# Will this change to a Trainium2 kernel pass its check?

The kernel runs 3 model parts in a row (falcon, hunyuan, whisper) on the 8 cores of one Trainium2 chip. It is written with Tile and Bass and kept as a source tree under src/, which a build step joins into one file. The check builds it, runs it in the instruction-level simulator with the race detector on, and compares the outputs with a reference. The source before the change passes.

## The change

~~~diff
--- a/src/common/layout.py
+++ b/src/common/layout.py
@@ -69,7 +69,7 @@
     ahead=(2, 0, 1), memT=(0, 1), kv=(2, 3, 4), kv_late=(6, 7),
     x=(5, 6), gram=(7,),
     cqrows=(0,), cqgb=(5,), cq=(7,), cqT=(7,), cqcT=(5,),
-    cs=(0, 3), PT=(0, 1, 3, 4), norm=(0,), co=(2,), coc=(5,),
+    cs=(0, 3), PT=(0, 3, 1, 4), norm=(0,), co=(2,), coc=(5,),
     upgb=(4,), x2t=(7,), up=(0, 1, 2, 3, 4), dn=(7, 5, 0), ln3=(6,), red=(4,),
 )
 def _apart(what, spans):
--- a/src/whisper/plan.py
+++ b/src/whisper/plan.py
@@ -98,8 +98,8 @@
     gather_mixC(k)
     k.res1 = residual(k, k.xb, 4, 0, "res1")
     run("K10 K11 K20 K21")
-    run("M0 norms")
-    o_projection(k, lambda: run("T30 T31"), lambda: run("T40 K30"), lambda: run("K31"))
+    run("M0 norms v_bias")
+    o_projection(k, lambda: run("T30 T31 V00 V01"), lambda: run("T40 K30"), lambda: run("K31"))
 def to_cross_mix(k, down):
     bg, run = k.bg, k.bg.run
     down.settle()
@@ -116,7 +116,7 @@
     step()
     run("T50 T51")
     step()
-    run("v_bias K50 K51")
+    run("V10 V11 K50 K51")
     step()
     run("M4")
     bg.settle()
@@ -124,8 +124,8 @@
     down.deliver(2)
     now, k.later = down_weights(k)
     bg.loads += now
-    cross_q(k, lambda: run("V00"))
-    run("V01 V10")
+    cross_q(k, lambda: run("V20"))
+    run("V21")
     swap_cq(k)
     cross_q_tiles(k)
     bg.settle()
@@ -153,12 +153,11 @@
     cross_exp(k, 1)
     k.nc.scalar.preload_act_table_set("gelu_apprx_tanh_and_others")
     value(4, load=False)
-    cross_transpose(k, 0, 0)
-    cross_transpose(k, 0, 1)
     cross_norm(k, 0)
     value(5, load=False)
-    cross_transpose(k, 1, 0)
-    cross_transpose(k, 1, 1)
+    for g in range(2):
+        for j in range(2):
+            cross_transpose(k, j, g)
     cross_norm(k, 1)
     cross_mix(k, [(0, f) for f in range(6)] + [(1, f) for f in range(5)])
     cross_spread(k)
~~~

## Review

The diff reorders PT banks in src/common/layout.py and moves v_bias, V00, V01, V10, V11, V20, V21 between steps in src/whisper/plan.py. Around the hunks of the plan, in what order do the named background steps run before and after the change, and who else runs between them?

~~~text
$ cat -n src/whisper/plan.py | sed -n '75,154p'
75	    run("D30")
76	    self_scores(k, 0)
77	    self_scores(k, 1)
78	    evacuate_v(k)
79	    run("D31 D32")
80	    self_softmax(k, 0)
81	    self_softmax(k, 1)
82	    k.bg.settle()
83	    down.send(3)
84	    self_mix_transpose(k, (0, 1))
85	    self_mix(k, (0, 1))
86	    gather_mixO(k)
87	    row_tables(k)
88	    late_constants(k)
89	    down.finish(1)
90	    run("D40 D41")
91	    self_transposes_c(k)
92	    run("D42")
93	    self_scores(k, 2)
94	    run("k_bias own K00 K01")
95	    self_softmax(k, 2)
96	    self_mix_transpose(k, (2,))
97	    self_mix(k, (2,))
98	    gather_mixC(k)
99	    k.res1 = residual(k, k.xb, 4, 0, "res1")
100	    run("K10 K11 K20 K21")
101	    run("M0 norms")
102	    o_projection(k, lambda: run("T30 T31"), lambda: run("T40 K30"), lambda: run("K31"))
103	def to_cross_mix(k, down):
104	    bg, run = k.bg, k.bg.run
105	    down.settle()
106	    down.send(4)
107	    bg.loads += up_weights(k)
108	    steps = [*down.steps(2), *down.steps(3)]
109	    step = lambda: steps.pop(0)()
110	    run("T41")
111	    fold_cq(k)
112	    run("M2 K40")
113	    swap_k(k, 0, 4)
114	    run("K41")
115	    spread_cq(k)
116	    step()
117	    run("T50 T51")
118	    step()
119	    run("v_bias K50 K51")
120	    step()
121	    run("M4")
122	    bg.settle()
123	    swap_k(k, 4, 6)
124	    down.deliver(2)
125	    now, k.later = down_weights(k)
126	    bg.loads += now
127	    cross_q(k, lambda: run("V00"))
128	    run("V01 V10")
129	    swap_cq(k)
130	    cross_q_tiles(k)
131	    bg.settle()
132	    k.kv = "kv_late"
133	    k.res2 = residual(k, k.x1f, 5, 2, "res2", more=6)
134	    def value(f, load=True, swap=1):
135	        run(" ".join(unit for unit in ("V%d0" % f, "V%d1" % f) if unit in bg.units), load=load)
136	        bg.settle()
137	        if swap:
138	            swap_v(k, f + 1 - swap, f + 1)
139	    value(0, swap=0)
140	    step()
141	    value(1, swap=2)
142	    step()
143	    value(2)
144	    step()
145	    run("V30")
146	    cross_scores(k, 0)
147	    cross_max(k, 0)
148	    value(3)
149	    cross_qc_tile(k)
150	    cross_exp(k, 0)
151	    cross_scores(k, 1)
152	    cross_max(k, 1)
153	    cross_exp(k, 1)
154	    k.nc.scalar.preload_act_table_set("gelu_apprx_tanh_and_others")
~~~

Starting from the diff alone, the names that moved are v_bias, the V steps, cross_transpose and the PT bank row. Where does src/ define and use them, and which files hold the background runner that carries the step names?

~~~text
$ grep -rnE 'v_bias|"V|'"'"'V|"V\{|def cross_|PT\b|def run\b|def need|def v_' src
src/hunyuan/cross.py:84:def cross_scores(k, g):
src/hunyuan/cross.py:102:def cross_turn(k, g, p):
src/hunyuan/cross.py:110:def cross_values(k, g, pt):
src/hunyuan/ahead.py:16:    alloc_heads, alloc_norm, alloc_stats, ln_apply, qk_out, qk_turn, qkv_bias, qkv_matmul, rms_apply, rms_scale, rms_square,
src/hunyuan/ahead.py:57:    def run(name, steps, deps, prio):
src/hunyuan/ahead.py:104:    k.Vall = k.keep("Vall", [128, 8, 2, 2, E + 1], BF, "early")
src/hunyuan/ahead.py:168:            qkv_bias(k, tt, qk.tile, vv.tile, cell["z"])
src/hunyuan/context.py:3:from src.common.layout import EARLY, HUNYUAN, HUNYUAN_BANKS, HUNYUAN_KEPT
src/hunyuan/context.py:7:        memory = Memory(program.arena, HUNYUAN, HUNYUAN_KEPT, HUNYUAN_BANKS, early=EARLY)
src/hunyuan/qkv.py:49:def qkv_bias(k, tt, qk, vv, z):
src/hunyuan/qkv.py:82:    k.V = k.at("V", [128, NT, 2, E + 1], BF)
src/whisper/cross_attn.py:31:def cross_q(k, meanwhile):
src/whisper/cross_attn.py:53:def cross_q_tiles(k):
src/whisper/cross_attn.py:64:def cross_qc_tile(k):
src/whisper/cross_attn.py:72:def cross_scores(k, j):
src/whisper/cross_attn.py:78:        k.PT = k.keep("PT", [128, 12, 240], BF)
src/whisper/cross_attn.py:91:def cross_max(k, j):
src/whisper/cross_attn.py:96:def cross_exp(k, j):
src/whisper/cross_attn.py:104:def cross_transpose(k, j, g):
src/whisper/cross_attn.py:106:    pp = k.bank("PT", [128, 6, 120], BF)
src/whisper/cross_attn.py:108:    dst = k.PT[:, 6 * g : 6 * g + 6, 0:192].rearrange("p n (h t) -> p n h t", h=2)
src/whisper/cross_attn.py:115:        copy(nc, ACT, k.PT[:, 6 * g : 6 * g + 6, 192:240], pp[:, :, 2 * NB : 120])
src/whisper/cross_attn.py:117:def cross_norm(k, j):
src/whisper/cross_attn.py:131:def cross_spread(k):
src/whisper/cross_attn.py:139:def cross_mix(k, tiles, last=False):
src/whisper/cross_attn.py:152:        nc.tensor.matmul(k.oT[:], lhsT=o, rhs=k.PT[:, kt, 0 : 2 * T], **fl)
src/whisper/cross_attn.py:153:        nc.tensor.matmul(k.oC[:], lhsT=c, rhs=k.PT[:, kt, 2 * T : 240], **fl)
src/whisper/cross_attn.py:155:def cross_out(k):
src/whisper/plan.py:20:from src.whisper.vectors import constants, feature_columns, late_constants, more_constants, qkv_bias, row_tables
src/whisper/plan.py:57:    qkv_bias(k)
src/whisper/plan.py:119:    run("v_bias K50 K51")
src/whisper/plan.py:127:    cross_q(k, lambda: run("V00"))
src/whisper/plan.py:128:    run("V01 V10")
src/whisper/plan.py:135:        run(" ".join(unit for unit in ("V%d0" % f, "V%d1" % f) if unit in bg.units), load=load)
src/whisper/plan.py:145:    run("V30")
src/whisper/vectors.py:71:def qkv_bias(k):
src/whisper/vectors.py:113:    def v_bias():
src/whisper/vectors.py:118:    return k_bias, norms, own, v_bias
src/whisper/self_attn.py:101:    pp = k.bank("sPT", [T, n, T], BF)
src/whisper/self_attn.py:102:    k.sPT = k.keep("sPT" + tag, [T, n, T], BF)
(70 lines in all)
~~~

The plan shows V00 run inside cross_q and V01 V10 before swap_cq; the grep places cross_transpose at src/whisper/cross_attn.py:104 and cross_norm at 117. Does cross_norm read or write what cross_transpose uses, and is each (j, g) order safe for the PT banks and for k.PT?

~~~text
$ cat -n src/whisper/cross_attn.py | sed -n '1,80p'
1	import concourse.bass as bass
2	from src.common.base import ALU, BF, F32, NC, block
3	from src.common.evacuate import ACT, DVE, copy, hi_lo
4	from src.common.ordering import scoped
5	from src.common.softmax import exp_rows, row_max
6	from src.common.tensor import chain, turn
7	from src.whisper.config import CW, HF, NA, NB, SCALE, T, TC
8	from src.whisper.project import project_columns, token_stats
9	@scoped
10	def fold_cq(k):
11	    nc = k.nc
12	    rows = k.bank("cqrows", [2, CW], F32)
13	    k.w_cq.moving(nc, rows[:], lambda a: k.lnB[:, a, 0:2], last=False)
14	    k.last = nc.tensor.matmul(rows[:], lhsT=k.second[:], rhs=k.b_cq[:], start=False, stop=True)
15	    full = k.keep("cqrows", [2, CW])
16	    copy(nc, DVE, full[:], rows[:])
17	    k.cq_rows = k.keep("cqrows_hilo", [2, 2, CW], BF)
18	    hi_lo(nc, k.cq_rows[:, 0, :], k.cq_rows[:, 1, :], full[:])
19	    k.row_of = k.keep("row_of", [2, 2, T], BF)
20	    for n in range(2):
21	        nc.vector.tensor_copy(k.row_of[:, n, :], k.ident[0:2, n : n + 1].broadcast_to([2, T]))
22	@scoped
23	def spread_cq(k):
24	    nc = k.nc
25	    ps = k.bank("cqgb", [T, 2, CW], F32)
26	    for n in range(2):
27	        chain(nc, ps[:, n, :], [(k.row_of[:, n, :], k.cq_rows[:, part, :]) for part in range(2)])
28	    k.cq_gb = k.keep("cq_gb", [T, 2, CW])
29	    copy(nc, ACT, k.cq_gb[:], ps[:])
30	@scoped
31	def cross_q(k, meanwhile):
32	    nc = k.nc
33	    both = k.bank("cq", [T, CW + 2], F32)
34	    ps = both[:, 0:CW]
35	    k.w_cq.moving(nc, ps, lambda a: k.X1[:, a, :])
36	    meanwhile()
37	    nmean, rstd = token_stats(k, k.ST1, "ln2", both[:, CW:])
38	    tmp = k.keep("cq_tmp", [T, CW])
39	    nc.vector.scalar_tensor_tensor(
40	        out=tmp[:], in0=k.cq_gb[:, 0, :], scalar=nmean, in1=ps, op0=ALU.mult, op1=ALU.add
41	    )
42	    k.cq = k.keep("cq", [T, CW], BF)
43	    nc.vector.scalar_tensor_tensor(
44	        out=k.cq[:], in0=tmp[:], scalar=rstd, in1=k.cq_gb[:, 1, :], op0=ALU.mult, op1=ALU.add
45	    )
46	@scoped
47	def swap_cq(k):
48	    def moves(par):
49	        at = (128, 0)[par]
50	        return [(flip, [(k.cqc[:, 32 * par : 32 * par + 32], k.cq[:, at : at + 32])]) for flip in (1, 0)]
51	    k.exchange.pair(moves, "local")
52	@scoped
53	def cross_q_tiles(k):
54	    nc = k.nc
55	    pt = k.bank("cqT", [128, T], BF)
56	    turn(nc, [(pt[:], k.cq[:, bass.ds(k.o_at, 128)])], k.ident)
57	    for h in range(2):
58	        p = slice(64 * h, 64 * h + 64)
59	        copy(nc, DVE, k.QA[p, NA * h : NA * h + NA], pt[p, 0:NA])
60	    for h in range(2):
61	        p = slice(64 * h, 64 * h + 64)
62	        copy(nc, DVE, k.QB[p, NB * h : NB * h + NB], pt[p, NA:T])
63	@scoped
64	def cross_qc_tile(k):
65	    nc = k.nc
66	    ptc = k.bank("cqcT", [64, TC], F32)
67	    nc.tensor.matmul(
68	        ptc[:], lhsT=k.cqc[:], rhs=k.ident[:T, bass.ds(k.t_at, TC)], start=True, stop=True
69	    )
70	    copy(nc, ACT, k.QC[0:64, 2 * NB : 120], ptc[:])
71	@scoped
72	def cross_scores(k, j):
73	    nc = k.nc
74	    if j == 0:
75	        k.P, k.scores = [], []
76	        k.c_mx, k.c_nm = (k.keep(n, [120, 2]) for n in ("c_mx", "c_nm"))
77	        k.c_sum = k.keep("c_sum", [120, 3])
78	        k.PT = k.keep("PT", [128, 12, 240], BF)
79	    s = k.bank("cs", [120, 3, 512], F32)
80	    flat = s[:].rearrange("p b n -> p (b n)")
~~~

The plan (src/whisper/plan.py:135) takes units from bg.units through bg.run, and the diff moves V units earlier. Where in src/ are units, loads, settle and the kv tiles handled, and where are the swap_v and swap_k exchanges?

~~~text
$ grep -rnE 'units|\.loads|def settle|class Background|swap_v|swap_k|kv_late|"kv"|k\.kv|Vraw|def keep|def bank|def at\b' src
src/hunyuan/plan.py:23:    loads = k.wcq[1].loads()
src/hunyuan/plan.py:28:    k.stream.section("w_co", [k.wco.loads()])
src/hunyuan/plan.py:71:    k.stream.plain(*k.wup.loads())
src/hunyuan/plan.py:103:    k.stream.after_arrival("w_down", k.wdn.loads(), k.rall[:])
src/hunyuan/attention.py:13:    k.units = [{"id": (hf, h), "neg": k.neg.next()} for hf in range(2) for h in range(2)]
src/hunyuan/attention.py:15:        k.units[2 * hf]["mix"] = k.units[2 * hf + 1]["mix"] = k.mix.next()
src/hunyuan/attention.py:52:    unit = lambda n: k.units[n]
src/hunyuan/ffn.py:52:        self.units = {f"D{tt}{c}": (lambda tt=tt, c=c: self.chunk(tt, c)) for tt in range(NT) for c in range(3)}
src/hunyuan/ffn.py:100:    def settle(self):
src/hunyuan/ahead.py:123:        kv, cell = Later(lambda: k.bank("tp", [128, 2, SL], F32, name="kv")), {}
src/hunyuan/ahead.py:136:        k.stream.section("w_o", [k.wo.loads()])
src/hunyuan/ahead.py:139:        k.stream.section("w_cq", [k.wcq[0].loads()])
src/whisper/mlp.py:101:def settle_exit(k):
src/whisper/plan.py:4:from src.whisper.background import background, swap_k, swap_v
src/whisper/plan.py:11:from src.whisper.loads import down_weights, late_weights, load_rest, up_weights
src/whisper/plan.py:51:    k.bg.units.update(down.units)
src/whisper/plan.py:73:    k.bg.loads += late_weights(k)
src/whisper/plan.py:107:    bg.loads += up_weights(k)
src/whisper/plan.py:113:    swap_k(k, 0, 4)
src/whisper/plan.py:123:    swap_k(k, 4, 6)
src/whisper/plan.py:126:    bg.loads += now
src/whisper/plan.py:132:    k.kv = "kv_late"
src/whisper/plan.py:135:        run(" ".join(unit for unit in ("V%d0" % f, "V%d1" % f) if unit in bg.units), load=load)
src/whisper/plan.py:138:            swap_v(k, f + 1 - swap, f + 1)
src/whisper/plan.py:170:    k.bg.loads += k.later
src/whisper/vectors.py:88:def vector_units(k):
src/whisper/vectors.py:91:        ps = k.bank(k.kv, [128, 3], F32)
src/whisper/vectors.py:98:        k.lnB, out = feature_columns(k, k.rowsB, "lnB", k.kv, BF)
src/whisper/vectors.py:105:        ps = k.bank(k.kv, [80, 2, 7], F32)
src/whisper/vectors.py:114:        ps = k.bank(k.kv, [128, 320], F32)
src/whisper/loads.py:24:    k.rest = [w_o, [*load_frames(k, range(AHEAD, NF)), *k.w_cq.loads()]]
src/whisper/loads.py:25:    k.first += [load.tile[:] for load in [*w_qkv, *k.w_ck.loads(), *w_o, *k.rest[1], *k.w_cv.loads()]]
src/whisper/loads.py:28:    k.stream.after_arrival("w_ck", k.w_ck.loads(), ap)
src/whisper/loads.py:55:    return [co, *([load] for load in k.w_cv.loads())]
src/whisper/loads.py:59:    loads = k.w_up.loads()
src/whisper/loads.py:63:    loads = k.w_down.loads()
src/whisper/background.py:7:from src.whisper.vectors import vector_units
src/whisper/background.py:10:    return Background(k.stream, kv_units(k), clash, lambda: k.last)
src/whisper/background.py:11:def kv_units(k):
src/whisper/background.py:17:    k.kv = "kv"
(70 lines in all)
~~~

Lines 1 to 80 of cross_attn.py do not show the transposes or cross_norm; lines 79 to 156 are opened here. What do cross_exp, cross_transpose, cross_norm, cross_mix touch, and does any (j, g) order break a write to k.PT?

~~~text
$ cat -n src/whisper/cross_attn.py | sed -n '79,156p'
79	    s = k.bank("cs", [120, 3, 512], F32)
80	    flat = s[:].rearrange("p b n -> p (b n)")
81	    for lo, hi in ((0, 512), (512, 768), (768, 1024), (1024, 1280), (1280, 1536)):
82	        at = lo % HF
83	        if lo < HF:
84	            parts = [((k.QA, k.QB)[j], k.kn[:, bass.ds(k.k_at + at, hi - lo)]), (k.QC, k.kco[:, at : at + hi - lo])]
85	        else:
86	            parts = [((k.QA, k.QB)[j], k.kx[:, at : at + hi - lo]), (k.QC, k.kcr[:, at : at + hi - lo])]
87	        for n, (q, kt) in enumerate(parts[: 1 + j]):
88	            nc.tensor.matmul(flat[:, lo:hi], lhsT=q[:], rhs=kt, start=n == 0, stop=n == j)
89	    k.scores.append(flat)
90	@scoped
91	def cross_max(k, j):
92	    nc, jj = k.nc, slice(j, j + 1)
93	    row_max(nc, k.c_mx[:, jj], k.scores[j])
94	    nc.vector.tensor_scalar(out=k.c_nm[:, jj], in0=k.c_mx[:, jj], scalar1=-SCALE, scalar2=None, op0=ALU.mult)
95	@scoped
96	def cross_exp(k, j):
97	    nc, flat, jj = k.nc, k.scores[j], slice(j, j + 1)
98	    k.P.append(k.at(f"P{j}", [120, 2 * HF], BF))
99	    for n in range(1 + j):
100	        w = 2 * HF // (1 + j)
101	        part = slice(w * n, w * n + w)
102	        exp_rows(nc, k.P[j][:, part], flat[:, part], k.c_nm[:, jj], SCALE, k.c_sum[:, j + n : j + n + 1])
103	@scoped
104	def cross_transpose(k, j, g):
105	    nc = k.nc
106	    pp = k.bank("PT", [128, 6, 120], BF)
107	    turn(nc, [(pp[:, n, :], k.P[j][:, block(6 * g + n)]) for n in range(6)], k.ident)
108	    dst = k.PT[:, 6 * g : 6 * g + 6, 0:192].rearrange("p n (h t) -> p n h t", h=2)
109	    if j == 0:
110	        src = pp[:].rearrange("p n (h t) -> p n h t", h=2)
111	        copy(nc, DVE, dst[:, :, :, 0:NA], src)
112	    else:
113	        src = pp[:, :, 0 : 2 * NB].rearrange("p n (h t) -> p n h t", h=2)
114	        copy(nc, DVE, dst[:, :, :, NA:T], src)
115	        copy(nc, ACT, k.PT[:, 6 * g : 6 * g + 6, 192:240], pp[:, :, 2 * NB : 120])
116	@scoped
117	def cross_norm(k, j):
118	    nc = k.nc
119	    if j == 0:
120	        k.c_rl = k.keep("c_rl", [120, 2])
121	        k.c_R = k.keep("c_R", [120, 2, T], BF)
122	        k.c_RC = k.keep("c_RC", [120, TC], BF)
123	    else:
124	        nc.vector.tensor_tensor(out=k.c_sum[:, 1:2], in0=k.c_sum[:, 1:2], in1=k.c_sum[:, 2:3], op=ALU.add)
125	    rl = k.c_rl[:, j : j + 1]
126	    nc.vector.reciprocal(out=rl, in_=k.c_sum[:, j : j + 1])
127	    nc.vector.tensor_scalar(out=k.c_R[:, j, :], in0=k.tok[:, j, :], scalar1=rl, scalar2=None, op0=ALU.mult)
128	    if j:
129	        nc.vector.tensor_scalar(out=k.c_RC[:], in0=k.tokC[:], scalar1=rl, scalar2=None, op0=ALU.mult)
130	@scoped
131	def cross_spread(k):
132	    nc = k.nc
133	    so = k.bank("norm", [128, T + TC], F32)
134	    chain(nc, so[:, 0:T], [(k.sel[:, j, :], k.c_R[:, j, :]) for j in range(2)])
135	    nc.tensor.matmul(so[:, T : T + TC], lhsT=k.ones[:120, 0:128], rhs=k.c_RC[:], start=True, stop=True)
136	    k.norm = k.keep("norm", [128, T + TC])
137	    copy(nc, ACT, k.norm[:], so[:])
138	@scoped
139	def cross_mix(k, tiles, last=False):
140	    nc = k.nc
141	    first = not hasattr(k, "oT")
142	    if first:
143	        k.oT = k.bank("co", [128, 2 * T], F32)
144	        k.oC = k.bank("coc", [128, TC], F32)
145	    for n, (g, f) in enumerate(tiles):
146	        kt = 6 * g + f
147	        fl = dict(start=first and n == 0, stop=last and n == len(tiles) - 1)
148	        if g == 0:
149	            o, c = k.vo[:, f, :], k.vn[:, f, 64:192]
150	        else:
151	            o, c = k.vr[:, f, 0:128], k.vr[:, f, 64:192]
152	        nc.tensor.matmul(k.oT[:], lhsT=o, rhs=k.PT[:, kt, 0 : 2 * T], **fl)
153	        nc.tensor.matmul(k.oC[:], lhsT=c, rhs=k.PT[:, kt, 2 * T : 240], **fl)
154	@scoped
155	def cross_out(k):
156	    nc = k.nc
~~~

The grep points to src/whisper/background.py, which constructs Background at line 10 and from which plan.py:4 imports swap_v. What does a V unit allocate, which bank does it take through k.kv, and what does clash guard?

~~~text
$ cat -n src/whisper/background.py | sed -n '1,80p'
1	from src.common.base import ALU, BF, F32, block
2	from src.common.evacuate import ACT, DVE, copy, shift
3	from src.common.ordering import scoped
4	from src.common.planner import Background
5	from src.whisper.config import HF, NF, NK
6	from src.whisper.frames import AHEAD, alloc_frames, turn_frames
7	from src.whisper.vectors import vector_units
8	def background(k):
9	    clash = lambda pending, name: pending[:1] == "T" and name[0] not in "TD" and pending[1] == name[1]
10	    return Background(k.stream, kv_units(k), clash, lambda: k.last)
11	def kv_units(k):
12	    nc = k.nc
13	    alloc_frames(k)
14	    k.kn = k.keep("kn", [128, 2 * HF], BF)
15	    k.vn = k.keep("vn", [128, NF, 320], BF)
16	    k.b_ckf = k.keep("b_ckf", [128, 3])
17	    k.kv = "kv"
18	    def transpose(f, half):
19	        def unit():
20	            pt = k.bank("memT", [128, 5, 128], BF)
21	            dst = turn_frames(k, f, half, pt)
22	            return lambda: copy(nc, (DVE, ACT)[half], dst, pt[:])
23	        return unit
24	    def k_heads(f, n):
25	        cell = {}
26	        dst, bias = k.kn[:, block(NF * n + f)], k.b_ckf[:, n : n + 1]
27	        cols = slice(192 * n, 192 * n + 128)
28	        def multiply(half):
29	            of_mem = lambda a: k.memT[f][:, a, :]
30	            k.last = k.w_ck.stationary(nc, cell["ps"][:], of_mem, cols, range(5 * half, 5 * half + 5))
31	        def first():
32	            cell["ps"] = k.bank(k.kv, [128, 128], F32)
33	            multiply(0)
34	        def second():
35	            multiply(1)
36	            ps = cell["ps"]
37	            return lambda: shift(nc, (DVE, ACT)[n], dst, ps[:], bias)
38	        def whole():
39	            first()
40	            return second()
41	        return first, second, whole
42	    def k_middle(f):
43	        def unit():
44	            ps = k.bank(k.kv, [128, 128], F32)
45	            for a in range(NK):
46	                for b in range(2):
47	                    nc.tensor.matmul(
48	                        ps[64 * b : 64 * b + 64, :], lhsT=k.w_ck.row(a)[:, 128:192], rhs=k.memT[f + b][:, a, :],
49	                        start=a == 0, stop=a == NK - 1,
50	                    )
51	            def out():
52	                for b in range(2):
53	                    half = slice(64 * b, 64 * b + 64)
54	                    shift(nc, ACT, k.kco[0:64, block(f + b)], ps[half, :], k.b_ckf[half, 2:3])
55	            return out
56	        return unit
57	    def v_block(f):
58	        cell = {}
59	        def first():
60	            cell["ps"] = ps = k.bank(k.kv, [128, 320], F32)
61	            k.last = k.w_cv.moving(nc, ps[:], lambda a: k.memT[f][:, a, :], ts=range(0, 5))
62	        def second():
63	            ps = cell["ps"]
64	            k.last = k.w_cv.moving(nc, ps[:], lambda a: k.memT[f][:, a, :], ts=range(5, NK))
65	            return lambda: nc.vector.tensor_tensor(out=k.vn[:, f, :], in0=ps[:], in1=k.b_cvb[:], op=ALU.add)
66	        return [first, second]
67	    k_bias, norms, own, v_bias = vector_units(k)
68	    units = dict(k_bias=k_bias, norms=norms, own=own, v_bias=v_bias)
69	    for f in range(NF):
70	        v = v_block(f)
71	        for n in range(2):
72	            if f >= AHEAD:
73	                units[f"T{f}{n}"] = transpose(f, n)
74	            for part, unit in zip(("a", "b", ""), k_heads(f, n)):
75	                units[f"K{f}{n}{part}"] = unit
76	            units[f"V{f}{n}"] = v[n]
77	        if f % 2 == 0:
78	            units[f"M{f}"] = k_middle(f)
79	    return units
80	@scoped
~~~

The diff edits the bank table at src/common/layout.py:72, and kv, kv_late, cs and PT stand beside it. Which bytes of SBUF do the P tiles share with others?

~~~text
$ cat -n src/common/layout.py | sed -n '1,80p'
1	KB = 1024
2	END = 207 * KB + 512
3	SHARED = (209920, END)
4	FALCON = dict(
5	    w_up0=0, w_up1=16 * KB,
6	    x_late=0,
7	    h_in=16 * KB,
8	    w_o=32 * KB,
9	    mix_in=48 * KB,
10	    outbuf=32 * KB,
11	    own=76 * KB,
12	    h2=64 * KB,
13	    x2=80 * KB,
14	    mix_src=88 * KB,
15	    x=92 * KB, xn=100 * KB, h=108 * KB, w_qkv=124 * KB, v=148 * KB, ka=153 * KB, qa=161 * KB, pt=169 * KB,
16	    mix=181 * KB, junk=182 * KB,
17	    w_up2=92 * KB, w_up3=108 * KB, w_down1=124 * KB, w_down2=140 * KB, recv=156 * KB, part=168 * KB,
18	    rest=181 * KB,
19	)
20	FALCON_KEPT = [(189 * KB, SHARED[0])]
21	FALCON_BANKS = dict(acc=(0, 1), s0=(2,), s1=(3,), st=(4,), pv=(6, 7))
22	R4 = 0
23	R0 = R4 + 24640
24	R5 = R0 + 32768
25	E1 = R5 + 13824
26	R2 = E1 + 21440
27	R1 = R2 + 34144
28	R3 = R1 + 30976
29	E2 = R3 + 16896
30	E3 = E2 + 23904
31	HUNYUAN = dict(
32	    wmodA=156 * KB, wmodB=167 * KB, cond=180 * KB, silt=180 * KB + 352, sil=180 * KB + 384, part66=180 * KB + 416,
33	    mods=R2, bm01r=R2 + 11264, wqkv=R2 + 16896, bqkvr=R2 + 28512, hrows=R2 + 29920,
34	    bqkv=R2 - 1056, sq=R2 - 1568, ss=R2 - 1184, hT=R2, zn=R2 + 30048, z=R3 + 5632,
35	    w_o=R1, w_cq=R0, w_co=R2, qT=R4, kT=R4 + 3072, V=R4 + 6144, pt=R4 + 8288, mix=R4 + 22112,
36	    memx=R3, wckv=R5 + 8192,
37	    p=R4, cpt=R4 + 4096, mix2=R4 + 7168, mix2T=R4 + 9984, q2=R4 + 12096, x2b=R4 + 13632, csq=R4 + 15744,
38	    qc=R5, cT=R5 + 3072, x2rows=R5 + 5184, rall=R5 + 8000, x2tok=R5 + 11072, cAll=R3,
39	    w_up=R1, part=R1 + 16896, w_down=R0, hid=R0 + 22528,
40	    t4=R4, o=R4 + 5632, xb=R4 + 7168, u3=R4 + 17856, recv0=R1 + 25344, outg0=R1 + 28160, recv=R2, outg=R2 + 16896,
41	)
42	EARLY = [(E1, R2 - 1568), (E2, E3)]
43	HUNYUAN_KEPT = [(E3, SHARED[0])]
44	HUNYUAN_BANKS = dict(
45	    condT=(5,), modps=(6, 7), b01ps=(5,), bqkvps=(6,), turnh=(4,),
46	    tp=(4, 5, 6, 7),
47	    e=(0, 2),
48	    xot=(4, 5), mxt=(3, 7), acc=(0, 1, 2, 4, 5, 6),
49	    cacc=(0, 1), cs=(3, 4, 7, 3, 0, 1, 4, 7), css=(2,), ctp=(5,), cpv=(6,), m2t=(2,), coacc=(0, 1, 7),
50	    mean=(3,), var=(4,), gps=(6,), bps=(5,), xps=(6, 7),
51	    up=(0, 1, 2, 3, 4, 5), dn=(6, 7, 6, 0, 1, 2) + (0, 1) * 4 + (0, 1, 3, 5),
52	)
53	WHISPER = dict(
54	    mem0=R1 + 16896, mem1=R1 + 19456, mem2=R1 + 22016,
55	    memT=R1, w_coO=R0 + 22528, w_coC=R0 + 25088,
56	    P0=E1 + 17280, P1=E2,
57	)
58	WHISPER_EARLY = [(E1, R2), (E2, E3), (R4 + 9280, R4 + 17856)]
59	WHISPER_UP = [(E1 + 7680, E1 + 17280), (E2 + 17280, E2 + 19840), (E2 + 3200, E2 + 5760)]
60	WHISPER_DOWN = [(R2, R2 + 7680), (E2 + 5760, E2 + 10880)]
61	WHISPER_BESIDE = [(R3, E2), (R1 + 7680, R1 + 16896), (R5, R5 + 11072), (R4 + 17856, R0), (R0 + 31744, R5),
62	                  (R0 + 16896, R0 + 22528), (R2 + 16896, R2 + 19712)]
63	WHISPER_BEHIND = [(R1 + 16896, R1 + 25344)]
64	WHISPER_TAIL = [(R1, R1 + 7680)]
65	WHISPER_KEPT = WHISPER_BESIDE + WHISPER_BEHIND + WHISPER_TAIL
66	WHISPER_BANKS = dict(
67	    lnA=(5,), hT=(7, 5), b_qkv=(2,), xres=(3,), qk=(6,), v=(7,),
68	    qkT=(5,), qkcT=(7,), s=(6, 5, 7), sPT=(6,), smix=(5,),
69	    ahead=(2, 0, 1), memT=(0, 1), kv=(2, 3, 4), kv_late=(6, 7),
70	    x=(5, 6), gram=(7,),
71	    cqrows=(0,), cqgb=(5,), cq=(7,), cqT=(7,), cqcT=(5,),
72	    cs=(0, 3), PT=(0, 1, 3, 4), norm=(0,), co=(2,), coc=(5,),
73	    upgb=(4,), x2t=(7,), up=(0, 1, 2, 3, 4), dn=(7, 5, 0), ln3=(6,), red=(4,),
74	)
75	def _apart(what, spans):
76	    spans = sorted(spans)
77	    for (_, end), (start, _) in zip(spans, spans[1:]):
78	        assert end <= start, (what, end, start)
79	def _of(places, **sizes):
80	    return [(places[key], places[key] + size) for key, size in sizes.items()]
~~~

background.py shows the V unit reads k.w_cv, k.memT[f] and k.b_cvb and adds into k.vn; it takes a bank named by k.kv. Where in src/ are w_cv, w_co, b_cvb, memT, rows and the loads' stream defined and used?

~~~text
$ grep -rnE 'w_cv|b_cvb|b_cv\b|rowsB|w_coO|w_coC|late_weights|down_weights|up_weights|memT|vector_units|\bsection\(|def after_arrival' src
src/hunyuan/cross.py:16:        Load(k.wckv, [(k.wckv[:, i, :, :], rows_along(k.ins[n], 8)) for i, n in enumerate(("w_ck", "w_cv"))]),
src/hunyuan/cross.py:22:    copy(k.nc, DVE, k.memT[:, 4 * g:4 * g + 4, :], tp[:])
src/hunyuan/cross.py:24:    chain(k.nc, kv[:], [(k.memT[:, kt, block(i)], k.wckv[:, :, kt, :]) for kt in range(8)])
src/hunyuan/cross.py:34:    k.memT = k.keep("memT", [128, 8, M_TXT], BF, "early")
src/hunyuan/config.py:18:        "w_ck": cols, "w_cv": cols, "b_ck": vec, "b_cv": vec,
src/hunyuan/plan.py:18:    return 1.6, lambda: k.stream.section("hunyuan", plan)
src/hunyuan/plan.py:28:    k.stream.section("w_co", [k.wco.loads()])
src/hunyuan/vectors.py:47:    return [k.late.load(), on_all_partitions(k, k.bckv, ("b_ck", "b_cv"), SL)]
src/hunyuan/ahead.py:136:        k.stream.section("w_o", [k.wo.loads()])
src/hunyuan/ahead.py:139:        k.stream.section("w_cq", [k.wcq[0].loads()])
src/hunyuan/ahead.py:141:        k.stream.section("text", [plan_text(k), plan_late_vectors(k)])
src/whisper/cross_attn.py:166:    tiles = [(k.w_coO[:, r, :], k.CO[:, r, 0:T]) for r in range(NC)]
src/whisper/cross_attn.py:167:    tiles += [(k.w_coC[:, i, :], k.CO[:, 2 * i : 2 * i + 2, T:]) for i in range(4)]
src/whisper/config.py:19:    for n in ("w_ck", "w_cv"):
src/whisper/config.py:21:    for n in ("b_ck", "b_cv"):
src/whisper/frames.py:13:    k.memT = {}
src/whisper/frames.py:14:    k.stream.section("mem", [load_frames(k, range(AHEAD))])
src/whisper/frames.py:17:    return k.memT[f][:, 5 * half : 5 * half + 5, :]
src/whisper/frames.py:20:    k.memT[f] = k.keep(f"memT{f}", [128, NK, 128], BF, "early")
src/whisper/frames.py:26:        k.memT[f] = k.at("memT", [128, NK, 128], BF, f"memT{f}", plus=2560 * (f - AHEAD))
src/whisper/plan.py:11:from src.whisper.loads import down_weights, late_weights, load_rest, up_weights
src/whisper/plan.py:73:    k.bg.loads += late_weights(k)
src/whisper/plan.py:107:    bg.loads += up_weights(k)
src/whisper/plan.py:125:    now, k.later = down_weights(k)
src/whisper/vectors.py:88:def vector_units(k):
src/whisper/vectors.py:98:        k.lnB, out = feature_columns(k, k.rowsB, "lnB", k.kv, BF)
src/whisper/vectors.py:108:                ps[:, m, 0:4], lhsT=k.rowsB[:, own_columns(k, m)], rhs=k.ident[:4, :4], start=True, stop=True
src/whisper/vectors.py:115:        spread_row(nc, ps[:], k.ones, k.b_cv[:])
src/whisper/vectors.py:116:        k.b_cvb = k.keep("b_cv_bc", [128, 320], BF)
src/whisper/vectors.py:117:        return lambda: copy(nc, ACT, k.b_cvb[:], ps[:])
src/whisper/loads.py:15:    k.w_cv = weight(k, "w_cv", 320, 5, frame=early)
src/whisper/loads.py:25:    k.first += [load.tile[:] for load in [*w_qkv, *k.w_ck.loads(), *w_o, *k.rest[1], *k.w_cv.loads()]]
src/whisper/loads.py:26:    k.stream.section("whisper", [vectors(k), w_qkv])
src/whisper/loads.py:30:    k.stream.section("whisper_rest", k.rest)
src/whisper/loads.py:33:        ("rowsA", D, ("g_a", "b_a")), ("rowsB", D, ("g_c", "b_c", "g_m", "b_m")),
src/whisper/loads.py:34:        ("rowsO", CW, ("b_o", "b_co", "b_down")), ("b_ck", 320, ("b_ck",)), ("b_cv", 320, ("b_cv",)),
src/whisper/loads.py:48:def late_weights(k):
src/whisper/loads.py:49:    k.w_coO = k.at("w_coO", [128, NC, CW], BF)
src/whisper/loads.py:50:    k.w_coC = k.at("w_coC", [128, 4, CW], BF)
src/whisper/loads.py:51:    k.nc.gpsimd.memset(k.w_coC[0:64], 0.0)
(63 lines in all)
~~~

Line 4 of background.py names src/common/planner.py as the home of Background. How does run walk the units, when does it issue a load, what does it do with a pending copy, and what does settle do?

~~~text
$ cat -n src/common/planner.py | sed -n '1,80p'
1	from src.common.ordering import under, wait_for
2	def mm_us(n, count=1):
3	    return count * max(n / 1950.0 + 0.0005, 0.026)
4	def act_us(n, scaled=False):
5	    return (0.27 if scaled else 0.18) + n / 1200.0
6	def dve_us(n, rate=1):
7	    return 0.07 + n / (960.0 * rate)
8	SEM_US = 0.12
9	class Op:
10	    __slots__ = ("name", "ways", "deps", "prio", "opens", "closes", "lag", "end", "seq", "engine", "last", "pace")
11	    def __init__(self, name, ways, deps, prio, opens, closes, lag, seq, pace):
12	        self.name, self.ways, self.prio, self.lag = name, ways, prio, lag
13	        self.opens = (opens,) if isinstance(opens, str) else opens or ()
14	        self.closes = [c if isinstance(c, tuple) else (c, c.opens[0]) for c in closes]
15	        self.deps = [d for d in (*deps, pace) if d is not None]
16	        self.seq, self.end, self.engine, self.last, self.pace = seq, None, None, None, pace
17	class Later:
18	    def __init__(self, make):
19	        self.make, self.tile = make, None
20	    def open(self):
21	        self.tile = self.make()
22	        return self.tile
23	    def opened(self):
24	        return self.open() if self.tile is None else self.tile
25	    def __getitem__(self, key):
26	        return self.tile[key]
27	class Planner:
28	    def __init__(self, tc, exchange, banks):
29	        self.tc, self.nc, self.exchange, self.ops = tc, tc.nc, exchange, []
30	        self.clock = {"sp": 0.9}
31	        self.slots, self.turn, self.log = {}, {}, []
32	        for tag, n in banks.items():
33	            self.add_banks(tag, n)
34	    def add_banks(self, tag, n):
35	        self.slots[tag], self.turn[tag] = [0.0] * n, 0
36	    def op(self, name, ways, deps=(), prio=0, opens=None, closes=(), lag=SEM_US, pace=None, scope=None):
37	        if scope:
38	            ways = {engine: (us, under(self.nc, scope, emit)) for engine, (us, emit) in ways.items()}
39	        one = Op(name, ways, deps, prio, opens, list(closes), lag, len(self.ops), pace)
40	        self.ops.append(one)
41	        return one
42	    def accumulate(self, tag, steps, prio, after=None, scope=None):
43	        first = prev = None
44	        for name, us, emit, deps in steps:
45	            opens = tag if first is None else None
46	            prev = self.op(name, {"pe": (us, emit)}, [prev or after, *deps], prio, opens=opens, scope=scope)
47	            first = first or prev
48	        return first, prev
49	    def load(self, name, mbytes, emit, deps=(), prio=0, pace=None):
50	        return self.op(name, {"sp": (mbytes / 0.29, emit)}, deps, prio, lag=2.3, pace=pace)
51	    def send(self, name, emit, deps, prio, lag):
52	        return self.op(name, {"pool": (0.5, emit)}, deps, prio, lag=lag, scope=name)
53	    def settle(self, name, group, sent, us, prio):
54	        a = self.op(name + ".wait", {name: (us, lambda: None)}, [sent], lag=0.0)
55	        return self.op(name, {"pool": (0.1, lambda: self.exchange.settle(group))}, [a], prio, scope=name)
56	    def _start(self, o, eng):
57	        ready = 0.0
58	        for d in o.deps:
59	            ready = max(ready, d.end + (d.lag if d.engine != eng else 0.0))
60	        for tag in o.opens:
61	            slot = self.slots[tag][self.turn[tag]]
62	            if slot is None:
63	                return None
64	            ready = max(ready, slot)
65	        return max(ready, self.clock.get(eng, 0.0))
66	    def _pick(self, avail):
67	        first, able = {}, {}
68	        for o in avail:
69	            found = [(s + cost, s, eng) for eng, (cost, _) in o.ways.items() if (s := self._start(o, eng)) is not None]
70	            if found:
71	                _, start, eng = min(found)
72	                able.setdefault(eng, []).append((start, o))
73	                first[eng] = min(first.get(eng, start), start)
74	        assert able, "planner: every available op waits for a PSUM bank, such as " + avail[0].name
75	        eng = min(first, key=first.get)
76	        start, o = min(
77	            ((start, o) for start, o in able[eng] if start <= first[eng] + 0.02), key=lambda so: (so[1].prio, so[1].seq)
78	        )
79	        return o, eng, start
80	    def run(self):
~~~

The grep showed the tiles of the w_cv loads listed in k.first at src/whisper/loads.py:25 and the loads themselves returned at line 55, with late_weights taken at src/whisper/plan.py:73. What order do the loads have, and is w_cv issued by the time V00 runs inside the o_projection step?

~~~text
$ cat -n src/whisper/loads.py | sed -n '1,75p'
1	from src.common.base import BF, NC
2	from src.common.ordering import hold
3	from src.common.stream import Load
4	from src.common.vectors import rows_load, side_by_side
5	from src.common.weights import Weight, rows_along
6	from src.whisper.config import CW, D, NF, NK, NM, UP
7	from src.whisper.frames import AHEAD, load_frames
8	def weight(k, name, cols, per=None, n=NK, **how):
9	    return Weight(k, name, rows_along(k.ins[name][:, :], n), n, cols, per, **how)
10	def load_first(k):
11	    ins, early = k.ins, "early"
12	    k.w_qkv = [weight(k, "w_" + n, CW, frame=early) for n in "qkv"]
13	    k.w_ck = weight(k, "w_ck", 320, 5, frame=early)
14	    k.mem = {f: k.ahead(f"mem{f}", [128, D], BF) for f in range(AHEAD, NF)}
15	    k.w_cv = weight(k, "w_cv", 320, 5, frame=early)
16	    k.w_oO = k.ahead("w_oO", [128, NC, CW], BF)
17	    k.w_oC = k.ahead("w_oC", [128, 2, CW], BF)
18	    k.w_cq = weight(k, "w_cq", CW, frame=early)
19	    wo = ins["w_o"][:, :].rearrange("(i r) c -> r i c", r=320)
20	    mid = ins["w_o"][:, :].rearrange("(i r) c -> i r c", r=320)[:, 128:192].rearrange("i (s q) c -> i s (q c)", q=2)
21	    w_o = [Load(k.w_oO, [(k.w_oO[:, 0::2], wo[0:128]), (k.w_oO[:, 1::2], wo[192:320])])]
22	    w_o += [Load(k.w_oC, [(k.w_oC[:].rearrange("p q c -> p (q c)"), mid)])]
23	    w_qkv = [w.load(0) for w in k.w_qkv]
24	    k.rest = [w_o, [*load_frames(k, range(AHEAD, NF)), *k.w_cq.loads()]]
25	    k.first += [load.tile[:] for load in [*w_qkv, *k.w_ck.loads(), *w_o, *k.rest[1], *k.w_cv.loads()]]
26	    k.stream.section("whisper", [vectors(k), w_qkv])
27	def load_k(k, ap):
28	    k.stream.after_arrival("w_ck", k.w_ck.loads(), ap)
29	def load_rest(k):
30	    k.stream.section("whisper_rest", k.rest)
31	def vectors(k):
32	    rows = [
33	        ("rowsA", D, ("g_a", "b_a")), ("rowsB", D, ("g_c", "b_c", "g_m", "b_m")),
34	        ("rowsO", CW, ("b_o", "b_co", "b_down")), ("b_ck", 320, ("b_ck",)), ("b_cv", 320, ("b_cv",)),
35	        ("b_cq", CW, ("b_cq",)), ("b_up", UP, ("b_up",)),
36	    ]
37	    loads = []
38	    for name, width, inputs in rows:
39	        tile = k.ahead(name, [len(inputs), width], BF)
40	        setattr(k, name, tile)
41	        loads.append(rows_load(k, tile, inputs))
42	    k.b_qkv = k.ahead("b_qkv", [1, 3 * CW], BF)
43	    return loads + [side_by_side(k, k.b_qkv, ("b_q", "b_k", "b_v"), CW)]
44	def landed(k):
45	    for ap in k.first:
46	        hold(k.nc.sync, ap)
47	    k.first = []
48	def late_weights(k):
49	    k.w_coO = k.at("w_coO", [128, NC, CW], BF)
50	    k.w_coC = k.at("w_coC", [128, 4, CW], BF)
51	    k.nc.gpsimd.memset(k.w_coC[0:64], 0.0)
52	    wco = k.ins["w_co"][:, :].rearrange("(i r) c -> r i c", r=320)
53	    co = [Load(k.w_coO, [(k.w_coO[:, 0::2], wco[0:128])]), Load(k.w_coO, [(k.w_coO[:, 1::2], wco[192:320])])]
54	    co += [Load(k.w_coC, [(k.w_coC[64:128], wco[128:192])])]
55	    return [co, *([load] for load in k.w_cv.loads())]
56	def up_weights(k):
57	    landed(k)
58	    k.w_up = weight(k, "w_up", UP, 2, frame="up")
59	    loads = k.w_up.loads()
60	    return [loads[0:2], loads[2:4], loads[4:]]
61	def down_weights(k):
62	    k.w_down = weight(k, "w_down", D, 1, NM, frame="down")
63	    loads = k.w_down.loads()
64	    return [[load] for load in loads[:3]], [loads[3:]]
~~~

loads.py:52-55 queues w_co first and w_cv after; planner.py:1-80 did not reach Background, so how run issues loads stays open. b_cv_bc is a kept tile now placed earlier, and layout.py:63 puts kept room over mem0 to mem2: where does src/common pick a kept tile's place, and where is Background?

~~~text
$ grep -rnE 'class (Memory|Arena|Background|Span)|def (keep|at|take|place|fit|ahead|alloc|settle|run|bank|_load)\b|self\.(loads|pending|units|kept|spans|room|free|gaps)|if .*(end|hi|stop) *[-<>]|early=' src/common
src/common/evacuate.py:31:    def run(self, name, reads, parts):
src/common/arena.py:4:class Arena:
src/common/arena.py:15:    def bank(self, name, shape, dtype, bank):
src/common/arena.py:19:        self.arena, self.spans = arena, [list(span) for span in spans]
src/common/arena.py:20:    def take(self, size):
src/common/arena.py:21:        for span in self.spans:
src/common/arena.py:25:        raise MemoryError(f"{size} bytes, left: {self.spans}")
src/common/arena.py:44:class Memory:
src/common/arena.py:47:        self.kept = Frame(arena, kept)
src/common/arena.py:50:    def at(self, key, shape, dtype, name=None, plus=0):
src/common/arena.py:52:    def keep(self, name, shape, dtype, frame=None):
src/common/arena.py:55:        return self.kept if name is None else self.frames[name]
src/common/arena.py:62:    def bank(self, key, shape, dtype, at=None, name=None):
src/common/weights.py:12:        def place(t0, m):
src/common/exchange.py:112:    def settle(self, name):
src/common/context.py:30:    def keep(self, name, shape, dtype=F32, frame=None):
src/common/planner.py:53:    def settle(self, name, group, sent, us, prio):
src/common/planner.py:80:    def run(self):
src/common/planner.py:117:class Background:
src/common/planner.py:119:        self.stream, self.units, self.clash, self.mark = stream, units, clash, mark
src/common/planner.py:120:        self.evacuate, self.pending = None, ""
src/common/planner.py:121:        self.loads = []
src/common/planner.py:122:    def run(self, names, load=True):
src/common/planner.py:124:            assert not self.clash(self.pending, name), (self.pending, name)
src/common/planner.py:126:                after = self.units.pop(name)()
src/common/planner.py:128:            self.evacuate, self.pending = after, name
src/common/planner.py:129:            if self.loads and load:
src/common/planner.py:130:                self.stream.behind(self.loads.pop(0), self.mark())
src/common/planner.py:131:    def settle(self):
src/common/planner.py:134:        self.evacuate, self.pending = None, ""
src/common/ordering.py:10:    def run():
src/common/ordering.py:15:    def run(k, *args, **kw):
~~~

planner.py:122-130 issues one queued load per unit, not per call; arena.py:20-25 walks the spans for kept tiles. Opened from that grep: does take keep first-fit order, how does Arena order a new tile or bank against an older one in the same bytes, and how does bank rotate kv and PT?

~~~text
$ cat -n src/common/arena.py | sed -n '1,72p'
1	from src.common.base import bytes_of
2	from src.common.layout import END
3	BANK = 2048
4	class Arena:
5	    def __init__(self, tc, stack):
6	        self.sbuf = stack.enter_context(tc.sbuf_pool(name="arena", bufs=1))
7	        self.psum = stack.enter_context(tc.psum_pool(name="banks", bufs=1))
8	        self.serial = 0
9	    def _name(self, name):
10	        self.serial += 1
11	        return f"{name}_{self.serial}"
12	    def tile(self, name, shape, dtype, offset):
13	        assert offset + bytes_of(shape, dtype) <= END, (name, shape, offset)
14	        return self.sbuf.tile(list(shape), dtype, name=self._name(name), offset=offset)
15	    def bank(self, name, shape, dtype, bank):
16	        return self.psum.tile(list(shape), dtype, name=self._name(name), offset=BANK * bank)
17	class Frame:
18	    def __init__(self, arena, spans):
19	        self.arena, self.spans = arena, [list(span) for span in spans]
20	    def take(self, size):
21	        for span in self.spans:
22	            if span[0] + size <= span[1]:
23	                span[0] += size
24	                return span[0] - size
25	        raise MemoryError(f"{size} bytes, left: {self.spans}")
26	    def tile(self, name, shape, dtype):
27	        return self.arena.tile(name, shape, dtype, self.take(bytes_of(shape, dtype)))
28	class Ring:
29	    def __init__(self, arena, name, shape, dtype, offset=0, n=1, banks=None):
30	        self.arena, self.name, self.shape, self.dtype = arena, name, shape, dtype
31	        self.offset, self.banks, self.turn = offset, banks, 0
32	        self.n = n if banks is None else len(banks)
33	    def next(self):
34	        k, self.turn = self.turn % self.n, self.turn + 1
35	        if self.banks is not None:
36	            return self.arena.bank(self.name, self.shape, self.dtype, self.banks[k])
37	        return self.arena.tile(self.name, self.shape, self.dtype, self.offset + k * bytes_of(self.shape, self.dtype))
38	class Turns:
39	    def __init__(self, tiles):
40	        self.tiles, self.turn = tiles, 0
41	    def next(self):
42	        self.turn += 1
43	        return self.tiles[(self.turn - 1) % len(self.tiles)]
44	class Memory:
45	    def __init__(self, arena, places, kept, banks, **frames):
46	        self.arena, self.places, self.banks = arena, places, banks
47	        self.kept = Frame(arena, kept)
48	        self.frames = {name: Frame(arena, spans) for name, spans in frames.items()}
49	        self.taken = dict.fromkeys(banks, 0)
50	    def at(self, key, shape, dtype, name=None, plus=0):
51	        return self.arena.tile(name or key, shape, dtype, self.places[key] + plus)
52	    def keep(self, name, shape, dtype, frame=None):
53	        return self.frame(frame).tile(name, shape, dtype)
54	    def frame(self, name):
55	        return self.kept if name is None else self.frames[name]
56	    def ring(self, key, shape, dtype, n=1, frame=None):
57	        if key in self.banks:
58	            return Ring(self.arena, key, shape, dtype, banks=self.banks[key])
59	        if key in self.places:
60	            return Ring(self.arena, key, shape, dtype, self.places[key], n)
61	        return Ring(self.arena, key, shape, dtype, self.frame(frame).take(n * bytes_of(shape, dtype)), n)
62	    def bank(self, key, shape, dtype, at=None, name=None):
63	        if at is None:
64	            banks = self.banks[key]
65	            at = banks[self.taken[key] % len(banks)]
66	            self.taken[key] += 1
67	        return self.arena.bank(name or key, shape, dtype, at)
~~~

arena.py:20-25 takes kept bytes in first-fit order, so the moved b_cv_bc may shift later kept tiles; the sizes around it were not read and that stays open. Arena lines 5-16 take tiles from Tile pools at fixed offsets; how Tile orders overlaps was not read. Bank rotation is at arena.py:62-67. What does the check say of the changed kernel?

## Verdict

1. The change moves v_bias, V00 and V01 up to the o_projection step, V10 to V21 before value(), defers the P0 transposes past value(5) and reorders the PT banks.
2. PT banks: the new loop order is (j0,g0), (j1,g0), (j0,g1), (j1,g1). With row (0,3,1,4) and arena.py:62-67, j0 keeps banks 0 and 1 and j1 keeps 3 and 4. cross_norm (cross_attn.py:117-129) touches neither P nor PT, and cross_mix follows the loop. Closed.
3. kv banks: a V unit takes one bank in first and reads it in second (background.py:57-66). The pairs V00/V01, V10/V11 and V20/V21 run with no other unit between; the copy of V21 is emitted by settle at plan.py:131, before cross_scores runs. Closed.
4. Bias: v_bias precedes V00 and its copy is emitted after the next unit (planner.py:122-130), ahead of the add of V01. The clash test passes for T31 before V00 and T51 before V10. Closed.
5. Loads: one queued group leaves per unit, unless the unit runs with load=False. The w_cv groups are queued at plan.py:73, well before V00; the third w_down group now leaves at V30. Likely harmless; its other users were not read.
6. Kept memory: b_cv_bc is taken earlier (arena.py:20-25), so neighbours may shift toward the mem0 to mem2 bytes (layout.py:54 and 63). Sizes were not read. This weighs most and stays open, judged likely harmless.

Forecast: passes.

## The check

~~~text
tile_stack_falcon_hunyuan_whisper.py: 52 modules, 3754 lines
Relative error of output 0 in the simulator: 4.741e-03
Relative error of output 1 in the simulator: 5.486e-03
Relative error of output 2 in the simulator: 7.074e-03
1 passed
~~~

## What the pass rests on

The check printed 1 passed; it did not show why, and the place of b_cv_bc stays open. The grep put v_bias at src/whisper/vectors.py:113-117. What does that unit allocate and write?

~~~text
$ cat -n src/whisper/vectors.py | sed -n '86,118p'
86	def own_columns(k, m):
87	    return bass.ds(k.col0 + m, CW // 2, 2)
88	def vector_units(k):
89	    nc = k.nc
90	    def k_bias():
91	        ps = k.bank(k.kv, [128, 3], F32)
92	        for n in range(2):
93	            to_column(nc, ps[:, n : n + 1], k.b_ck[:, 192 * n : 192 * n + 128], k.ones)
94	        for lo in (0, 64):
95	            to_column(nc, ps[lo : lo + 64, 2:3], k.b_ck[:, 128:192], k.ones)
96	        return lambda: copy(nc, DVE, k.b_ckf[:], ps[:])
97	    def norms():
98	        k.lnB, out = feature_columns(k, k.rowsB, "lnB", k.kv, BF)
99	        def beside_x2():
100	            out()
101	            for m, at in enumerate((30, 224)):
102	                copy(nc, DVE, k.X2[:, :, at : at + 2], k.lnB[:, m::2, 2:4])
103	        return beside_x2
104	    def own():
105	        ps = k.bank(k.kv, [80, 2, 7], F32)
106	        for m in range(2):
107	            nc.tensor.matmul(
108	                ps[:, m, 0:4], lhsT=k.rowsB[:, own_columns(k, m)], rhs=k.ident[:4, :4], start=True, stop=True
109	            )
110	            nc.tensor.matmul(ps[:, m, 4:7], lhsT=k.rowsO[:, m::2], rhs=k.ident[:3, :3], start=True, stop=True)
111	        k.own = k.keep("own", [80, 2, 7])
112	        return lambda: copy(nc, DVE, k.own[:], ps[:])
113	    def v_bias():
114	        ps = k.bank(k.kv, [128, 320], F32)
115	        spread_row(nc, ps[:], k.ones, k.b_cv[:])
116	        k.b_cvb = k.keep("b_cv_bc", [128, 320], BF)
117	        return lambda: copy(nc, ACT, k.b_cvb[:], ps[:])
118	    return k_bias, norms, own, v_bias
~~~

loads.py:14 makes the mem frames from AHEAD to NF through k.ahead and frames.py:13-26 holds memT. Which T unit reads mem frames 3 to 5, and at which bytes do they lie?

~~~text
$ cat -n src/whisper/frames.py | sed -n '1,40p'
1	from src.common.base import BF
2	from src.common.evacuate import ACT, copy
3	from src.common.ordering import scoped
4	from src.common.stream import Load
5	from src.common.tensor import turn
6	from src.whisper.config import D, NF, NK
7	AHEAD = 3
8	def load_frames(k, fs):
9	    rows = k.ins["mem"][:, :].rearrange("(f p) d -> p f d", p=128)
10	    return [Load(k.mem[f], [(k.mem[f][:], rows[:, f])]) for f in fs]
11	def load_ahead(k):
12	    k.mem = {f: k.at(f"mem{f}", [128, D], BF) for f in range(AHEAD)}
13	    k.memT = {}
14	    k.stream.section("mem", [load_frames(k, range(AHEAD))])
15	def turn_frames(k, f, half, ps):
16	    k.last = turn(k.nc, [(ps[:, a, :], k.mem[f][:, 5 * half + a :: NK]) for a in range(5)], k.ident)
17	    return k.memT[f][:, 5 * half : 5 * half + 5, :]
18	@scoped
19	def turn_ahead(k, f):
20	    k.memT[f] = k.keep(f"memT{f}", [128, NK, 128], BF, "early")
21	    for half in range(2):
22	        ps = k.bank("ahead", [128, 5, 128], BF)
23	        copy(k.nc, ACT, turn_frames(k, f, half, ps), ps[:])
24	def alloc_frames(k):
25	    for f in range(AHEAD, NF):
26	        k.memT[f] = k.at("memT", [128, NK, 128], BF, f"memT{f}", plus=2560 * (f - AHEAD))
~~~

arena.py:12-16 takes every tile from a Tile pool at a fixed offset. When a new tile covers bytes of an older one that is used again later, what does Tile do: wait, refuse, or let the bytes be read?

~~~text
$ grep -rnE 'overlap|released|already been|waiting for tile|potentially conflicting' lib/concourse/tile.py
(library or docs, not printed)
~~~

The diff reuses the bank row kv, and plan.py:101-131 leaves one copy pending while the next unit takes a bank. What do the pages in docs say of a tile that is used after a newer tile has taken its slot or its bytes?

~~~text
$ grep -rnE '(tile|slot|buffer).*(releas|overlap|reus)' docs
(library or docs, not printed)
~~~

vectors.py:116 keeps b_cv_bc as a 128 by 320 tile; frames.py shows T units read k.mem[f]; ahead-frame bytes for frames 3 to 5 are not shown. The docs grep points to programming-models/02-tile.md:48 on placed tiles. What happens to a later read of an earlier, covered tile?

~~~text
$ cat -n docs/trainium-docs/programming-models/02-tile.md | sed -n '46,60p'
(library or docs, not printed)
~~~

02-tile.md:46-60 says that the first write of a placed tile waits for the last use of tiles written earlier on its bytes. V00 and V01 now run inside o_projection at plan.py:102, and layout.py names bank row x=(5,6) against kv=(2,3,4); that x is the row of o_projection is likely, unread. What does a V bank at 5 (row coc) give?

The moved V00 and V01 are safe inside o_projection because the V unit takes its PSUM bank from the row kv, banks 2 to 4. The residual projection likely has an accumulation open in the row x, banks 5 and 6. With the V tile placed in bank 5 through the row coc, the matmul of V00 must wait for the last use of that open tile, whose later matmuls likely stand behind it on PE. The wait should never end, and Tile's scheduler should refuse the kernel.

~~~diff
--- a/src/whisper/background.py
+++ b/src/whisper/background.py
@@ -57,7 +57,7 @@
     def v_block(f):
         cell = {}
         def first():
-            cell["ps"] = ps = k.bank(k.kv, [128, 320], F32)
+            cell["ps"] = ps = k.bank("coc", [128, 320], F32)
             k.last = k.w_cv.moving(nc, ps[:], lambda a: k.memT[f][:, a, :], ts=range(0, 5))
         def second():
             ps = cell["ps"]
~~~

This should deadlock at the build: the scheduler likely reports V00's tile in bank 5 waiting for the o_projection tile there, whose later matmuls stand behind V00.

~~~text
tile_stack_falcon_hunyuan_whisper.py: 52 modules, 3754 lines
E   concourse.bass_interp.DeadlockException: Deadlock detected!
E   Tile coc_847_16626 (needed by I-16627, InstMatmult from src/common/tensor.py:3) is waiting for a slot of tag 'offset=10240 bytes=2048 bufs=1 align_bytes=32' of pool 'banks' (bufs=1); all of that tag's slots are held by x_842_16590.
E   If the tiles on a line above must be live at the same time, raise bufs= for their tag or give some of them another tag.
E   If tiles on the same bytes must be live at the same time, give one of them other bytes, for example with offset= or a larger ring window.
Core 0 deadlocked waiting for tile slot coc_847_16626 (space=PSUM, bytes=262144, tag=Some("offset=10240 bytes=2048 bufs=1 align_bytes=32_banks_98")) in I-16627
(cores stuck: [0]; every core's waits and its program are in check.log)
1 failed
~~~

## Why

The changed kernel passed. V00 and V01 now run inside o_projection, with their PSUM tile from row kv, banks 2 to 4, apart from row x, banks 5 and 6. docs/trainium-docs/programming-models/02-tile.md states that the first write of a tile placed by offset waits for the last use of tiles written earlier on its bytes. With every V tile in row coc, bank 5, Tile's scheduler reported a deadlock at the build: coc_847_16626 waited for the slot held by x_842_16590. That these are V00's and o_projection's tiles is likely, not printed. The runs do not isolate the PT order, the later P0 transposes, the loads or the place of b_cv_bc. In these runs V tiles in rows kv and kv_late passed, before and after the change, and V tiles in bank 5 deadlocked against an x tile.

Read before the verdict: src/whisper/plan.py:75-154, src/whisper/cross_attn.py:1-80, src/whisper/cross_attn.py:79-156, src/whisper/background.py:1-80, src/common/layout.py:1-80, src/common/planner.py:1-80, src/whisper/loads.py:1-75, src/common/arena.py:1-72.
